# Will this change to a Trainium2 kernel pass its check?

The kernel runs 3 model parts in a row (pythia, phi, minicpm) on the 8 cores of one Trainium2 chip. It is written with Tile and Bass and kept as a source tree under src/, which a build step joins into one file. The check builds it, runs it in the instruction-level simulator with the race detector on, and compares the outputs with a reference. The source before the change passes.

## The change

~~~diff
--- a/src/common/packing.py
+++ b/src/common/packing.py
@@ -5,7 +5,7 @@
 WAYS = (
     (600, 5), (300, 5), (600, 3), (1024, 3), (300, 8), (600, 4), (1536, 4), (1024, 4), (600, 2), (2048, 4), (1536, 2)
 )
-FOUND = (600, 5, 6)
+FOUND = (600, 3, 7)
 SEEDS, ROUNDS, HEAT = 1, 5000, 500
 ORDERS = (
     lambda t: (-t[2], t[1], -t[0]),
--- a/src/minicpm/attention.py
+++ b/src/minicpm/attention.py
@@ -2,7 +2,8 @@
 from src.common.pe import GROUPS, turn
 from src.common.softmax import exponentials, negated_max_of, row_max, total_and_inverse
 from src.minicpm.cache import (
-    latents, new_context, new_exponential, new_latent_columns, new_latent_values, new_scores, rot_evacuations,
+    context_rows, latents, new_context, new_exponential, new_latent_columns, new_latent_values, new_scores, rot_evacuations,
+    sequence_rows,
 )
 from src.minicpm.config import B, C, H, HL, ROW, SCALE
 from src.minicpm.loads import gate_up
@@ -57,25 +58,22 @@
     for s in range(2):
         dst = k.ptw[pair][:, s, first : first + n].rearrange("p b m u -> p (b m u)").bitcast(F32)
         k.copy(engines[s], dst, weight_bank(k, pair, groups, s)[:, 0 : n * H])
-def context_bank(k, pair):
-    return k.whole("context", pair)[:, 0 : 4 * H].rearrange("c (k s m) -> c k s m", k=2, s=2)
-def context(k, pair, s, groups):
-    ptw, i, out = k.ptw[pair], 2 * pair + s, context_bank(k, pair)
+def context(k, pair, groups):
     for g in groups:
         for b in (2 * g, 2 * g + 1):
             for u in range(2):
                 t = 4 * (2 * (b % 2) + u) + g
-                for n in range(2):
-                    start = (s, b, u, n) == (0, 0, 0, 0)
-                    k.mm(out[:, n, s, :], k.lat[i][:, t, n::2], ptw[:, s, b, :, u], start=start)
-def spread_reciprocals(k, pair):
-    out = k.whole("reciprocals", pair)[:, 0:P]
-    k.tr(out, k.rs[pair][:].to_broadcast([P, P]), k.identf[:])
-    k.copy("v", k.rsb[pair][:], out.rearrange("c (s m) -> c s m", s=2)[:, :, 0:H])
-def normalize_context(k, pair):
-    for n in range(2):
-        out = k.ctxt[:, n, 2 * pair : 2 * pair + 2, :]
-        k.mul("v", out, context_bank(k, pair)[:, n], k.rsb[pair][:])
+                for s in range(2):
+                    k.mm(context_rows(k, pair, s), k.ptw[pair][:, s, b, :, u], k.lat[2 * pair + s][:, t, :], start=(b, u) == (0, 0))
+def scale_context(k, pair, engines):
+    for s, letter in enumerate(engines):
+        rows = sequence_rows(s)
+        k.affine(letter, k.ctxn[rows, :], context_rows(k, pair, s), k.rs[pair][rows, :])
+def turn_context(k, pair):
+    out = k.whole16("context", pair)[:, 2 * C : 2 * C + 2 * P].rearrange("c (k q) -> c k q", k=2)
+    turn(k, [(out[:, n, :], k.ctxn[:, n::2]) for n in range(2)])
+    heads = out.rearrange("c k (s m) -> c k s m", s=2)[:, :, :, 0:H]
+    k.copy("v", k.ctxt[:, :, 2 * pair : 2 * pair + 2, :], heads)
 def score(k):
     k.stream.run("minicpm_gate_up0", gate_up(k, "score"))
     receive_queries(k)
@@ -107,6 +105,7 @@
         scores(k, 1, g)
         maximum(k, 1, g)
 def context_stage(k):
+    k.pool.memset(k.ctxn[:], 0.0)
     k.stream.run("minicpm_gate_up2", gate_up(k, "context"))
     for groups in ((0, 1), (2, 3)):
         weight_transposes(k, 0, groups)
@@ -116,27 +115,22 @@
     for g in range(4):
         pair_exponentials(k, 1, g)
     new_exponential(k, 1)
-    for groups in ((0, 1), (2, 3)):
-        for s in range(2):
-            context(k, 0, s, groups)
+    context(k, 0, (0, 1, 2, 3))
     new_context(k, 0)
-    spread_reciprocals(k, 0)
     weight_transposes(k, 1, (0, 1))
     weight_evacuations(k, 1, (0, 1), "vv")
-    normalize_context(k, 0)
-    context(k, 1, 0, (0, 1))
+    scale_context(k, 0, "vv")
+    context(k, 1, (0,))
     weight_transposes(k, 1, (2,))
     weight_evacuations(k, 1, (2,), "va")
-    context(k, 1, 1, (0, 1))
+    context(k, 1, (1,))
+    turn_context(k, 0)
     weight_transposes(k, 1, (3,))
     weight_evacuations(k, 1, (3,), "va")
     softmax_sums(k, 1)
     yield
-    context(k, 1, 0, (2,))
-    context(k, 1, 1, (2,))
-    spread_reciprocals(k, 1)
-    context(k, 1, 0, (3,))
-    context(k, 1, 1, (3,))
+    context(k, 1, (2, 3))
     new_context(k, 1)
-    normalize_context(k, 1)
+    scale_context(k, 1, "va")
+    turn_context(k, 1)
 
--- a/src/minicpm/cache.py
+++ b/src/minicpm/cache.py
@@ -79,10 +79,13 @@
         for pair in range(2):
             k.mm(out[rows, pair : pair + 1], k.qr[96:P, 2 * pair + s, :], k.ncol[96:P, pair, 4 + s : 5 + s])
     k.copy("v", k.snew[:], out[:, 0:2])
+def sequence_rows(s):
+    return slice(64 * s, 64 * s + H)
+def context_rows(k, pair, s):
+    return k.whole("context", pair)[sequence_rows(s), 0:C]
 def new_exponential(k, pair):
     exponentials(k, k.sums[pair][:, 4:5], k.snew[:, pair : pair + 1], k.nb[pair][:], SCALE)
 def new_context(k, pair):
-    for n in range(2):
-        out = k.whole("context", pair)[:, 2 * H * n : 2 * H * n + 2 * H]
-        k.mm(out, k.nlat[:, pair, n:C:2], k.dg[pair][:].rearrange("p s m -> p (s m)"))
+    for s in range(2):
+        k.mm(context_rows(k, pair, s), k.dg[pair][:, s, :], k.nlat[:, pair, 0:C])
 
--- a/src/minicpm/plan.py
+++ b/src/minicpm/plan.py
@@ -68,7 +68,7 @@
     **{f"sums{i}": held([P, 5], "score context", F32) for i in range(2)},
     **{f"total{i}": held([P, 1], "context", F32) for i in range(2)},
     **{f"rs{i}": held([P, 1], "context", F32) for i in range(2)},
-    **{f"rsb{i}": held([P, 2, H], "context", F32) for i in range(2)},
+    "ctxn": held([P, C], "context"),
     **{f"dg{i}": held([P, 2, H], "context") for i in range(2)},
     "ctxt": held([P, 2, BL, H], "context mix"),
     "mixrow": held([P, 640], "mix ffn"),
@@ -109,7 +109,6 @@
     "scores": ((0, 1, 2, 3), (4, 5, 6, 7)),
     "weights": {(0, 0): (0, 1), (0, 2): (2, 3), (1, 0): (1, 3), (1, 2): (4, 5), (1, 3): (1, 3)},
     "context": (0, 2),
-    "reciprocals": (2, 6),
     "heads": (0, 1, 2),
     "mix": (0, 1, 3, 4, 7),
     "w_o": (2, 6),
~~~

## Review

The change rewrites the context products of the minicpm attention and alters FOUND in packing. What do the current lines of src/minicpm/attention.py order around the context bank, the sums and the reciprocals?

~~~text
$ cat -n src/minicpm/attention.py | sed -n '1,80p'
1	from src.common.base import ALU, CORES, F32, P
2	from src.common.pe import GROUPS, turn
3	from src.common.softmax import exponentials, negated_max_of, row_max, total_and_inverse
4	from src.minicpm.cache import (
5	    latents, new_context, new_exponential, new_latent_columns, new_latent_values, new_scores, rot_evacuations,
6	)
7	from src.minicpm.config import B, C, H, HL, ROW, SCALE
8	from src.minicpm.loads import gate_up
9	def receive_queries(k):
10	    regions = [k.whole16("received", n)[:, 0 : HL * B] for n in range(3)]
11	    rope, *lat = [region.rearrange("p (h r i) -> p h r i", h=HL, r=CORES) for region in regions]
12	    flat = lambda out: out.rearrange("p r i -> p (r i)")
13	    pairs = [
14	        (flat(rope[rows, h]), k.qrecv[:, ROW * h + C : ROW * h + ROW]) for rows in GROUPS for h in range(HL)
15	    ]
16	    pairs += [
17	        (flat(lat[n][:, h]), k.qrecv[:, ROW * h + P * n : ROW * h + P * n + P]) for n in range(2) for h in range(HL)
18	    ]
19	    turn(k, pairs, k.ident[0:B, 0:B])
20	    for letter, dst, src in (("a", k.qr[:], rope), ("v", k.qe[:, 0], lat[0]), ("a", k.qe[:, 1], lat[1])):
21	        dst = dst[:, :, 0:H].rearrange("p i (h r) -> p i h r", r=CORES)
22	        k.copy(letter, dst, src.rearrange("p h r i -> p i h r"))
23	def scores_bank(k, pair, g):
24	    return k.whole("scores", [pair, g])
25	def rope_scores(k, pair):
26	    for s in range(2):
27	        i = 2 * pair + s
28	        for g, rows in enumerate(GROUPS):
29	            keys = k.rott[rows, 4 * i : 4 * i + 4, :].rearrange("p n s -> p (n s)")
30	            k.mm(scores_bank(k, pair, g)[64 * s : 64 * s + 64, :], k.qr[rows, i, :], keys, start=True)
31	def scores(k, pair, g):
32	    for n in range(2):
33	        for s in range(2):
34	            i = 2 * pair + s
35	            k.mm(scores_bank(k, pair, g)[64 * s : 64 * s + 64, :], k.qe[:, n, i, :], k.kt[i][:, g::4, :, n])
36	def maximum(k, pair, g):
37	    row_max(k, k.mx[pair][:, g : g + 1], scores_bank(k, pair, g))
38	def negated_max(k, pair):
39	    negated_max_of(k, k.nb[pair][:], k.mx[pair][:], k.snew[:, pair : pair + 1], SCALE, k.m4[pair][:])
40	def pair_exponentials(k, pair, g):
41	    src = scores_bank(k, pair, g).rearrange("q (b u p) -> q b p u", b=2, u=2)
42	    exponentials(k, k.pm[:, 2 * g : 2 * g + 2], src, k.nb[pair][:], SCALE, sums=k.sums[pair][:, g : g + 1])
43	def softmax_sums(k, pair):
44	    k.dve.tensor_scalar(k.dg[pair][:], k.idp[:], k.sums[pair][:, 4:5], None, ALU.mult)
45	    total_and_inverse(k, k.total[pair][:], k.rs[pair][:], k.sums[pair][:])
46	def weight_bank(k, pair, groups, s):
47	    return k.whole("weights", [(pair, groups[0]), s])
48	def weight_transposes(k, pair, groups):
49	    for g in groups:
50	        for b in (2 * g, 2 * g + 1):
51	            for s in range(2):
52	                rows, col = slice(64 * s, 64 * s + H), H * (b - 2 * groups[0])
53	                words = k.pm[rows, b].rearrange("q p u -> q (p u)").bitcast(F32)
54	                k.tr(weight_bank(k, pair, groups, s)[:, col : col + H], words, k.identf[rows, rows])
55	def weight_evacuations(k, pair, groups, engines):
56	    first, n = 2 * groups[0], 2 * len(groups)
57	    for s in range(2):
58	        dst = k.ptw[pair][:, s, first : first + n].rearrange("p b m u -> p (b m u)").bitcast(F32)
59	        k.copy(engines[s], dst, weight_bank(k, pair, groups, s)[:, 0 : n * H])
60	def context_bank(k, pair):
61	    return k.whole("context", pair)[:, 0 : 4 * H].rearrange("c (k s m) -> c k s m", k=2, s=2)
62	def context(k, pair, s, groups):
63	    ptw, i, out = k.ptw[pair], 2 * pair + s, context_bank(k, pair)
64	    for g in groups:
65	        for b in (2 * g, 2 * g + 1):
66	            for u in range(2):
67	                t = 4 * (2 * (b % 2) + u) + g
68	                for n in range(2):
69	                    start = (s, b, u, n) == (0, 0, 0, 0)
70	                    k.mm(out[:, n, s, :], k.lat[i][:, t, n::2], ptw[:, s, b, :, u], start=start)
71	def spread_reciprocals(k, pair):
72	    out = k.whole("reciprocals", pair)[:, 0:P]
73	    k.tr(out, k.rs[pair][:].to_broadcast([P, P]), k.identf[:])
74	    k.copy("v", k.rsb[pair][:], out.rearrange("c (s m) -> c s m", s=2)[:, :, 0:H])
75	def normalize_context(k, pair):
76	    for n in range(2):
77	        out = k.ctxt[:, n, 2 * pair : 2 * pair + 2, :]
78	        k.mul("v", out, context_bank(k, pair)[:, n], k.rsb[pair][:])
79	def score(k):
80	    k.stream.run("minicpm_gate_up0", gate_up(k, "score"))
~~~

The change writes k.dg[pair][:, s, :] as a stationary operand into rows 64*s of the context bank. How do the lines of src/minicpm/cache.py build nlat and the row layout of the two sequences?

~~~text
$ cat -n src/minicpm/cache.py | sed -n '1,80p'
1	from src.common import pipeline
2	from src.common.base import ACT, ALU, CORES, F32, P
3	from src.common.norm import inverse_rms
4	from src.common.pe import turn
5	from src.common.softmax import exponentials
6	from src.minicpm.config import B, C, EPS, H, KV, ROT, SCALE
7	def rot_transposes(k, pair):
8	    slots = lambda n: k.rot[pair][:, 4 * n : 4 * n + 4, :].rearrange("p t r -> p (t r)")
9	    turn(k, [(k.whole16("keys", pair)[:, P * n : P * n + P], slots(n)) for n in range(8)])
10	def rot_evacuations(k, pair, engines):
11	    src = k.whole16("keys", pair).rearrange("p (u n i s) -> p u i n s", u=2, n=4, i=2)
12	    dst = k.rott[:, 8 * pair : 8 * pair + 8, :].rearrange("p (i n) (s u) -> p u i n s", i=2, u=2)
13	    for u in range(2):
14	        k.copy(engines[u], dst[:, u], src[:, u])
15	def _half(half):
16	    return [4 * n + 2 * half + j for n in range(4) for j in range(2)]
17	def lat_transposes(k, i, half):
18	    for n, t in enumerate(_half(half)):
19	        words = k.lat[i][:, t, :].bitcast(F32)
20	        for g in range(2):
21	            rows, out = slice(64 * g, 64 * g + 64), k.whole("staging", [i, half, g])
22	            last = k.tr(out[:, 64 * n : 64 * n + 64], words[rows, :], k.identf[rows, rows])
23	    return last
24	def lat_evacuation(k, i, half, g, letter):
25	    words = k.kt[i][:].rearrange("w t p k -> w t (p k)").bitcast(F32)
26	    dst = words.rearrange("w (n h j) p -> w h n j p", h=2, j=2)[:, half]
27	    src = k.whole("staging", [i, half, g]).rearrange("w (n j s) -> w n j s", j=2, s=64)
28	    return k.copy(letter, dst[:, :, :, 64 * g : 64 * g + 64], src)
29	def latents(k, i, half, engines):
30	    lat_transposes(k, i, half)
31	    for g, letter in enumerate(engines):
32	        lat_evacuation(k, i, half, g, letter)
33	def early_latents(k, i):
34	    def step(half):
35	        drain = lambda g, letter: (k.engine(letter), lambda: lat_evacuation(k, i, half, g, letter))
36	        banks = [k.banks[k.bank_number("staging", [i, half, g])] for g in range(2)]
37	        return lambda: lat_transposes(k, i, half), [drain(g, letter) for g, letter in enumerate("va")], banks
38	    steps = [step(half) for half in range(2)]
39	    pipeline.run(k, f"early_latents{i}", steps, len(steps), whole=[k.kt[i], k.lat[i], k.identf])
40	def new_latent_rows(k):
41	    raw, rope, spread = k.kvrecv, KV - ROT, [B, CORES, KV]
42	    k.mul("p", k.nrow[:], raw[:], k.cm[:])
43	    k.mul("p", k.nturn[:, 0:16], raw[:, rope + 16 : KV], k.sm[:, 0:16])
44	    k.mul("p", k.nturn[:, 16:32], raw[:, rope : rope + 16], k.sm[:, 16:32])
45	    k.add("p", k.nrow[:, rope:], k.nrow[:, rope:], k.nturn[:])
46	    ranks = k.ranks[:].unsqueeze(2).to_broadcast(spread)
47	    k.mul("p", k.dexp[:], k.nrow[:].unsqueeze(1).to_broadcast(spread), ranks)
48	def new_latent(k):
49	    rows = [k.whole("position", pair)[:, 0 : C + ROT] for pair in range(2)]
50	    for pair in range(2):
51	        sel = k.sel[:, 2 * pair : 2 * pair + 2, :].rearrange("q s m -> q (s m)")
52	        k.mm(rows[pair], sel, k.dexp[:].rearrange("q r j -> q (r j)"), start=True)
53	    for pair in range(2):
54	        k.act.activation(k.junk[:], rows[pair][:, 0:C], ACT.Square, accum_out=k.ssq[:, pair : pair + 1])
55	    inverse_rms(k, k.rst[:], k.ssq[:], C, EPS)
56	    for pair in range(2):
57	        k.copy("a", k.nlat[:, pair, C:], rows[pair][:, C:])
58	def new_latent_values(k):
59	    for pair in range(2):
60	        row, rms = k.whole("position", pair)[:, 0:C], k.rst[:, pair : pair + 1]
61	        k.dve.scalar_tensor_tensor(k.nlat[:, pair, 0:C], row, rms, k.gcb[:], ALU.mult, ALU.mult)
62	def new_latent_columns(k):
63	    columns = k.whole("columns")[:, 384:396]
64	    for pair in range(2):
65	        for n, cols in enumerate((slice(0, C, 2), slice(1, C, 2), slice(C + ROT - P, C + ROT))):
66	            out = columns[:, 6 * pair + 2 * n : 6 * pair + 2 * n + 2]
67	            k.mm(out, k.nlat[:, pair, cols], k.ident[:, 0:P:64], start=pair == 0 and n == 0)
68	    k.copy("v", k.ncol[:].rearrange("p a b -> p (a b)"), columns)
69	def new_scores(k):
70	    out = k.whole("columns")
71	    for s in range(2):
72	        rows = slice(64 * s, 64 * s + 64)
73	        for pair in range(2):
74	            for n in range(2):
75	                col = k.ncol[:, pair, 2 * n + s : 2 * n + s + 1]
76	                k.mm(out[rows, pair : pair + 1], k.qe[:, n, 2 * pair + s, :], col, start=pair == 0 and n == 0)
77	    for s in range(2):
78	        rows = slice(64 * s, 64 * s + 64)
79	        for pair in range(2):
80	            k.mm(out[rows, pair : pair + 1], k.qr[96:P, 2 * pair + s, :], k.ncol[96:P, pair, 4 + s : 5 + s])
~~~

The change adds the tile ctxn and drops rsb and the reciprocals banks. Which stages does src/minicpm/plan.py give to the tiles near them?

~~~text
$ cat -n src/minicpm/plan.py | sed -n '1,80p'
1	from src.common.arena import held
2	from src.common.base import CORES, D, F32, KD, P
3	from src.minicpm.config import (
4	    B, BL, C, DOWN, FL, GATE_UP, GATE_UP_IN, H, HE, HL, HQ, KT_F, KV, NB, NL, Q, QW, REM, ROT, ROW, ROW_END, ST,
5	    WINDOW,
6	)
7	TILES = {
8	    **Q.tiles("wq", lambda n: [P, n, QW], lambda load: "fetch ask" if load else "hand ask"),
9	    "wkv": held([P, KD, KV], "hand ask"),
10	    "wuk": held([P, 2, HL * HE], "hand prepare"),
11	    **{f"lat{i}": held([P, ST, C], ("cache", "cache", "more_cache", "turn")[i] + " context") for i in range(BL)},
12	    **{f"rot{n}": held([P, 32, ROT], "more_cache keys") for n in range(2)},
13	    "wuv": held([P, 2, H, HE], "early mix"),
14	    "wo": held([P, 4, 5, NL], "early x2"),
15	    **GATE_UP.tiles("wg", lambda n: [P, 2, n, FL], lambda load: f"{GATE_UP_IN[load]} ffn"),
16	    **DOWN.tiles("wd", lambda n: [P, n, D], lambda load: "x2 ffn" if load == 1 else "mix ffn"),
17	    **{f"wdl{n}": held([P, D // 2], "x2 ffn") for n in range(2)},
18	    "wdr": held([REM, D], "mix ffn"),
19	    "rows": held([1, ROW_END], "fetch more_cache"),
20	    "gat": held([P, KD], "fetch turn"),
21	    "gmt": held([P, KD], "fetch ffn"),
22	    "s4": held([P, B], "select ffn"),
23	    "ranks": held([B, CORES], "select keys", F32),
24	    "sel4": held([B, BL], "select"),
25	    "sel": held([B, BL, 64], "select keys"),
26	    "idp": held([P, 2, H], "select context"),
27	    "gcb": held([P, C], "prepare score"),
28	    "cm": held([B, KV], "prepare keys", F32),
29	    "sm": held([B, ROT], "prepare keys", F32),
30	    "rope": held([P, ROT], "prepare ask"),
31	    "cs": held([P, 2], "prepare", F32),
32	    "nsin": held([P, 1], "prepare", F32),
33	    "m7": held([B, 2], "select prepare", F32),
34	    "x": held([B, D], "hand turn"),
35	    "xs": held([B, NL], "hand x2"),
36	    "xt": held([P, KD, B], "turn ask"),
37	    "sqjunk": held([B, D], "turn"),
38	    "ssum": held([B, 1], "turn ask", F32),
39	    "ra": held([B, 1], "ask", F32),
40	    "rab": held([B, HQ], "ask", F32),
41	    "rat": held([HQ, B], "ask", F32),
42	    "wukt": held([HE, HL, 2, P], "prepare ask"),
43	    "qpart": held([P, QW + WINDOW], "prepare ask"),
44	    "kvpart": held([P, KV], "ask"),
45	    "qt": held([HQ, HL * B], "ask"),
46	    "qsend": held([B, HL * ROW], "ask more"),
47	    "kvsend": held([B, KV], "ask more"),
48	    "qrecv": held([B, HL * ROW], "more_cache score"),
49	    "kvrecv": held([B, KV], "more_cache keys"),
50	    "nrow": held([B, KV], "keys", F32),
51	    "nturn": held([B, ROT], "keys", F32),
52	    "dexp": held([B, CORES, KV], "keys"),
53	    "junk": held([P, C], "keys"),
54	    "ssq": held([P, 2], "keys", F32),
55	    "rst": held([P, 2], "keys score", F32),
56	    "nlat": held([P, 2, C + ROT], "keys context"),
57	    "ncol": held([P, 2, 6], "score"),
58	    "snew": held([P, 2], "score context", F32),
59	    "qe": held([P, 2, BL, 64], "prepare more"),
60	    "qr": held([P, BL, 64], "prepare more"),
61	    **{f"kt{i}": held([P, ST, P, 2], ("keys score", "keys score", "score more", "more")[i]) for i in range(BL)},
62	    "rott": held([P, BL * 4, P], "keys more"),
63	    "pm": held([P, 8, P, 2], "more context"),
64	    **{f"ptw{i}": held([P, 2, 8, H, 2], "context") for i in range(2)},
65	    **{f"mx{i}": held([P, 4], "score context", F32) for i in range(2)},
66	    **{f"m4{i}": held([P, 1], "score context", F32) for i in range(2)},
67	    **{f"nb{i}": held([P, 1], "score context", F32) for i in range(2)},
68	    **{f"sums{i}": held([P, 5], "score context", F32) for i in range(2)},
69	    **{f"total{i}": held([P, 1], "context", F32) for i in range(2)},
70	    **{f"rs{i}": held([P, 1], "context", F32) for i in range(2)},
71	    **{f"rsb{i}": held([P, 2, H], "context", F32) for i in range(2)},
72	    **{f"dg{i}": held([P, 2, H], "context") for i in range(2)},
73	    "ctxt": held([P, 2, BL, H], "context mix"),
74	    "mixrow": held([P, 640], "mix ffn"),
75	    "mrecv": held([P, 640], "more_cache x2"),
76	    "mixt": held([P, 5, 4, B], "x2"),
77	    "part": held([P, NL], "x2 ffn"),
78	    "x2s": held([B, KD, B], "x2 ffn"),
79	    "x2t": held([P, KD, B], "more_cache ffn"),
80	    "h2t": held([P, KD, B], "ffn"),
~~~

The change sets FOUND to (600, 3, 7). How does src/common/packing.py place tiles in SBUF from FOUND, and what happens when that seed gives no fit?

~~~text
$ cat -n src/common/packing.py | sed -n '1,80p'
1	from bisect import insort
2	from itertools import product
3	from math import exp
4	from random import Random
5	WAYS = (
6	    (600, 5), (300, 5), (600, 3), (1024, 3), (300, 8), (600, 4), (1536, 4), (1024, 4), (600, 2), (2048, 4), (1536, 2)
7	)
8	FOUND = (600, 5, 6)
9	SEEDS, ROUNDS, HEAT = 1, 5000, 500
10	ORDERS = (
11	    lambda t: (-t[2], t[1], -t[0]),
12	    lambda t: (t[1], -t[2], -t[0]),
13	    lambda t: (t[1] - t[2], t[1], -t[0]),
14	    lambda t: -t[0] * (t[2] - t[1] + 1),
15	    lambda t: -t[0],
16	)
17	def place(tiles, keys, high, capacity):
18	    at, placed = {}, []
19	    for key in keys:
20	        size, first, last = tiles[key]
21	        low, there = 0, None
22	        for start, end, a, b in placed:
23	            if a <= last and first <= b:
24	                if low + size <= start:
25	                    if key not in high:
26	                        break
27	                    if low + size <= capacity:
28	                        there = min(start, capacity) - size
29	                low = max(low, end)
30	        if key in high and low + size <= capacity:
31	            there = capacity - size
32	        at[key] = low if there is None else there
33	        insort(placed, (at[key], at[key] + size, first, last))
34	    return at
35	def bundle(tiles, small):
36	    members = {}
37	    for key, (size, first, last) in tiles.items():
38	        members.setdefault((first, last) if size < small else key, []).append(key)
39	    return {key: (sum(tiles[k][0] for k in of), *tiles[of[0]][1:]) for key, of in members.items()}, members
40	def top(tiles, at):
41	    return max(at[key] + tiles[key][0] for key in at)
42	def clash(tiles, at):
43	    keys = sorted(at, key=lambda k: at[k])
44	    for n, a in enumerate(keys):
45	        for b in keys[n + 1 :]:
46	            if at[b] >= at[a] + tiles[a][0]:
47	                break
48	            if tiles[a][1] <= tiles[b][2] and tiles[b][1] <= tiles[a][2]:
49	                return a, b
50	def anneal(tiles, keys, high, capacity, seed):
51	    random, at = Random(seed), place(tiles, keys, high, capacity)
52	    beyond = {k: max(0, at[k] + tiles[k][0] - capacity) for k in keys}
53	    for n in range(ROUNDS):
54	        total = sum(beyond.values())
55	        if not total:
56	            break
57	        key = random.choice([k for k in keys if beyond[k]] if random.random() < 0.6 else keys)
58	        other, ends = keys, high
59	        if random.random() < 0.25:
60	            ends = high ^ {key}
61	        else:
62	            at_most = keys.index(key) if random.random() < 0.7 else len(keys) - 1
63	            other = [k for k in keys if k != key]
64	            other.insert(random.randrange(at_most + 1), key)
65	        there = place(tiles, other, ends, capacity)
66	        then = {k: max(0, there[k] + tiles[k][0] - capacity) for k in keys}
67	        worse = sum(then.values()) - total
68	        if worse <= 0 or random.random() < exp(-worse / (HEAT * (1 - n / ROUNDS))):
69	            keys, high, at, beyond = other, ends, there, then
70	    return at
71	def pack(tiles, capacity):
72	    low = []
73	    for small, long, seed in (FOUND, *((*way, seed) for seed, way in product(range(SEEDS), WAYS))):
74	        bundles, members = bundle(tiles, small)
75	        high = {k for k, (_, first, last) in bundles.items() if last - first < long}
76	        orders = [sorted(bundles, key=lambda k: order(bundles[k])) for order in ORDERS]
77	        best = min(orders, key=lambda keys: top(bundles, place(bundles, keys, high, capacity)))
78	        there = anneal(bundles, best, high, capacity, seed)
79	        low.append(top(bundles, there))
80	        if low[-1] <= capacity:
~~~

The lines showed old stages, tiles, and a packer that tries FOUND first and then the eleven WAYS with seed 0. Hazards named: SBUF overlap of ctxn or moved tiles, banks 0 and 2 shared by accumulation and transposes, row-sliced starts, ctxn reuse by pairs, stage lifetime. Where are whole, whole16, bank_number, affine, mm, turn and held defined?

~~~text
$ grep -rnE 'def (whole|whole16|bank_number|affine|mm|tr|turn|held|copy|mul|engine|pack|total_and_inverse)\b|BANKS|idp|FOUND|context_stage|pack\(|\.pool\.memset|^(B|C|H|BL|HE|ST), |^C =|^H =|^GROUPS' src
src/pythia/norm.py:15:        k.pool.memset(k.triples_of[i][:, 3 * n - 3 : 3 * n - 2], float(SPLIT))
src/pythia/config.py:26:GROUPS = [(i, 0, FIRST) for i in range(NT)] + [(i, CUT, NCH - FIRST) for i in range(NT - 1)]
src/pythia/config.py:27:GROUPS += [(NT - 1, CUT, 1), (NT - 1, CUT + CW, 1)]
src/pythia/layer.py:18:    TILES, BANKS, SHARDS, WARM = plan.TILES, plan.BANKS, config.SHARDS, config.WARM
src/pythia/plan.py:65:BANKS = {
src/pythia/passes.py:15:GROUPS = ((0, 2), (2, 5), (5, 8))
src/pythia/passes.py:73:    k.pool.memset(k.v[:, :, :, HD : HD + 1], 1.0)
src/pythia/passes.py:74:    k.pool.memset(k.qkT[64:P], 0.0)
src/pythia/passes.py:75:    k.pool.memset(k.mix[:, :, FQ:], 0.0)
src/common/report.py:7:    plans = {"shared": (constants.TILES, {})} | {layer.NAME: (layer.TILES, layer.BANKS) for layer in LAYERS}
src/common/report.py:9:    at = pack(tiles, SBUF_BYTES)
src/common/base.py:11:GROUPS = [list(range(CORES))]
src/common/layer.py:22:    def mm(self, out, weights, moving, start=False, stop=True):
src/common/layer.py:24:    def tr(self, out, in_, ident=None):
src/common/layer.py:29:    def engine(self, letter):
src/common/layer.py:31:    def copy(self, letter, out, in_):
src/common/layer.py:38:    def mul(self, letter, out, in0, in1):
src/common/layer.py:40:    def affine(self, letter, out, in_, gain, bias=None):
src/common/arena.py:22:def held(shape, life, dtype=BF16, bufs=1):
src/common/arena.py:45:        self.at = pack(self.lives, SBUF_BYTES)
src/common/arena.py:62:    def bank_number(self, owner, purpose, at):
src/common/arena.py:101:    def bank_number(self, purpose, at=None):
src/common/constants.py:24:    k.pool.memset(k.ones[:], 1.0)
src/common/constants.py:25:    k.pool.memset(k.mhalf[:], -0.5)
src/common/packing.py:8:FOUND = (600, 5, 6)
src/common/packing.py:71:def pack(tiles, capacity):
src/common/packing.py:73:    for small, long, seed in (FOUND, *((*way, seed) for seed, way in product(range(SEEDS), WAYS))):
src/common/pe.py:2:GROUPS = [slice(32 * g, 32 * g + 32) for g in range(4)]
src/common/pe.py:10:def turn(k, pairs, ident=None):
src/common/program.py:9:        plans = {"shared": (constants.TILES, {})} | {layer.NAME: (layer.TILES, layer.BANKS) for layer in layers}
src/common/softmax.py:20:def total_and_inverse(k, total, inverse, sums):
src/phi/down.py:35:    k.pool.memset(k.ahead[:], 0.0)
src/phi/layer.py:22:    TILES, BANKS, SHARDS, WARM = plan.TILES, plan.BANKS, config.SHARDS, config.WARM
src/phi/plan.py:67:BANKS = {
src/minicpm/config.py:6:H = 40
src/minicpm/config.py:11:C = 256
src/minicpm/layer.py:4:from src.minicpm.attention import context_stage, more, score
src/minicpm/layer.py:23:    TILES, BANKS, SHARDS, WARM = plan.TILES, plan.BANKS, config.SHARDS, config.WARM
src/minicpm/layer.py:28:        "context": context_stage, "mix": mix, "x2": x2, "ffn": ffn,
src/minicpm/layer.py:36:    def whole(self, purpose, at=None):
(50 lines in all)
~~~

The first lines of src/minicpm/attention.py ended inside score. In what order does context_stage call its helpers now, and in which place do softmax_sums of pair 0 and the yield stand?

~~~text
$ cat -n src/minicpm/attention.py | sed -n '79,145p'
79	def score(k):
80	    k.stream.run("minicpm_gate_up0", gate_up(k, "score"))
81	    receive_queries(k)
82	    rot_evacuations(k, 1, "aa")
83	    new_latent_values(k)
84	    rope_scores(k, 0)
85	    scores(k, 0, 0)
86	    maximum(k, 0, 0)
87	    scores(k, 0, 1)
88	    maximum(k, 0, 1)
89	    new_latent_columns(k)
90	    latents(k, 2, 0, "aa")
91	    scores(k, 0, 2)
92	    maximum(k, 0, 2)
93	    new_scores(k)
94	    scores(k, 0, 3)
95	    maximum(k, 0, 3)
96	def more(k):
97	    k.stream.run("minicpm_gate_up1", gate_up(k, "more"))
98	    latents(k, 2, 1, "aa")
99	    negated_max(k, 0)
100	    latents(k, 3, 0, "av")
101	    latents(k, 3, 1, "av")
102	    for g in range(4):
103	        pair_exponentials(k, 0, g)
104	    new_exponential(k, 0)
105	    rope_scores(k, 1)
106	    for g in range(4):
107	        scores(k, 1, g)
108	        maximum(k, 1, g)
109	def context_stage(k):
110	    k.stream.run("minicpm_gate_up2", gate_up(k, "context"))
111	    for groups in ((0, 1), (2, 3)):
112	        weight_transposes(k, 0, groups)
113	        weight_evacuations(k, 0, groups, "aa")
114	    negated_max(k, 1)
115	    softmax_sums(k, 0)
116	    for g in range(4):
117	        pair_exponentials(k, 1, g)
118	    new_exponential(k, 1)
119	    for groups in ((0, 1), (2, 3)):
120	        for s in range(2):
121	            context(k, 0, s, groups)
122	    new_context(k, 0)
123	    spread_reciprocals(k, 0)
124	    weight_transposes(k, 1, (0, 1))
125	    weight_evacuations(k, 1, (0, 1), "vv")
126	    normalize_context(k, 0)
127	    context(k, 1, 0, (0, 1))
128	    weight_transposes(k, 1, (2,))
129	    weight_evacuations(k, 1, (2,), "va")
130	    context(k, 1, 1, (0, 1))
131	    weight_transposes(k, 1, (3,))
132	    weight_evacuations(k, 1, (3,), "va")
133	    softmax_sums(k, 1)
134	    yield
135	    context(k, 1, 0, (2,))
136	    context(k, 1, 1, (2,))
137	    spread_reciprocals(k, 1)
138	    context(k, 1, 0, (3,))
139	    context(k, 1, 1, (3,))
140	    new_context(k, 1)
141	    normalize_context(k, 1)
~~~

The tile table showed ctxt held for context and mix. The table of banks was cut off. Which banks does src/minicpm/plan.py give to the other uses around context?

~~~text
$ cat -n src/minicpm/plan.py | sed -n '81,150p'
81	    "sq2": held([P, KD, B], "ffn"),
82	    "sqs": held([P, B], "ffn"),
83	    "r2": held([P, 1], "ffn", F32),
84	    "gz": held([P, 224], "mix ffn", F32),
85	    "hid": held([P, 224], "ffn"),
86	    "hidt": held([P, KT_F, B], "ffn"),
87	    "hidr": held([REM, B], "ffn"),
88	    "psend": held([P, CORES, NB], "ffn"),
89	    "precv": held([P, CORES, NB], "more_cache ffn"),
90	    "fin": held([P, NB], "ffn"),
91	}
92	BANKS = {
93	    "whole": (0, 1, 2, 3, 4, 5, 6, 7),
94	    "wait": {"mix": 2, "x2": 0, "activation": 2, "hid": 2, "shares": 0},
95	    "x": (0, 1),
96	    "rows": 0,
97	    "rms": 2,
98	    "w_uk": (1, 2),
99	    "new": 1,
100	    "queries": 2,
101	    "turned": 0,
102	    "absorbed": (0, 1),
103	    "rope": 3,
104	    "keys": (0, 5),
105	    "staging": (((2, 3), (0, 1)), ((2, 3), (0, 1)), ((4, 5), (6, 7)), ((4, 5), (6, 7))),
106	    "position": (6, 7),
107	    "columns": 7,
108	    "received": (4, 0, 1),
109	    "scores": ((0, 1, 2, 3), (4, 5, 6, 7)),
110	    "weights": {(0, 0): (0, 1), (0, 2): (2, 3), (1, 0): (1, 3), (1, 2): (4, 5), (1, 3): (1, 3)},
111	    "context": (0, 2),
112	    "reciprocals": (2, 6),
113	    "heads": (0, 1, 2),
114	    "mix": (0, 1, 3, 4, 7),
115	    "w_o": (2, 6),
116	    "x2": (3, 4),
117	    "gate_up": 1,
118	    "squares": 7,
119	    "hid": (0, 1, 3, 4),
120	    "down": (2, 7, 0),
121	    "out": 6,
122	}
~~~

The grep listed mm, tr, affine in src/common/layer.py and banks in src/common/arena.py; H is 40, C is 256; the bank table puts context in banks 0 and 2. How does the arena hold tiles and move bytes between lives?

~~~text
$ cat -n src/common/arena.py | sed -n '1,80p'
1	from itertools import count, takewhile
2	from typing import NamedTuple
3	from src.common.base import BF16, F32, P
4	from src.common.packing import pack
5	SBUF_BYTES = 207 * 1024
6	SMALL = 400
7	BANK_BYTES = 2048
8	ALIGN = 32
9	WIDTH = {BF16: 2, F32: 4}
10	class Held(NamedTuple):
11	    shape: tuple
12	    first: str
13	    last: str
14	    dtype: object
15	    bufs: int
16	    @property
17	    def bytes(self):
18	        n = WIDTH[self.dtype]
19	        for width in self.shape[1:]:
20	            n *= width
21	        return -(-n // ALIGN) * ALIGN * self.bufs
22	def held(shape, life, dtype=BF16, bufs=1):
23	    stages = life.split()
24	    return Held(tuple(shape), stages[0], stages[-1], dtype, bufs)
25	def lives(plans, timeline):
26	    begin, steps = {}, {}
27	    for n, stages in enumerate(timeline):
28	        for stage in stages.split():
29	            begin.setdefault(stage, n)
30	            steps[stage] = n
31	    staged = {stage.split(".")[0] for stage in steps}
32	    out = {}
33	    for owner, (tiles, _) in plans.items():
34	        for name, tile in tiles.items():
35	            ends = (0, len(timeline))
36	            if owner in staged:
37	                ends = begin[f"{owner}.{tile.first}"], steps[f"{owner}.{tile.last}"]
38	            assert ends[0] <= ends[1], f"{owner}.{name} ends before it begins"
39	            out[owner, name] = (tile.bytes, ends[0], ends[1] + (tile.bytes < SMALL and ends[1] < len(timeline)))
40	    return out
41	class Arena:
42	    def __init__(self, ctx, tc, plans, timeline):
43	        self.plans, self.timeline, self.step, self.keys = plans, timeline, 0, {}
44	        self.lives = lives(plans, timeline)
45	        self.at = pack(self.lives, SBUF_BYTES)
46	        self.sbuf = ctx.enter_context(tc.sbuf_pool(name="arena", bufs=1))
47	        self.psum = ctx.enter_context(tc.psum_pool(name="banks", bufs=1))
48	    def check(self, owner, name):
49	        _, first, last = self.lives[owner, name]
50	        assert first <= self.step <= last, f"{owner}.{name} is used in '{self.timeline[self.step]}', outside its life"
51	    def check_view(self, view):
52	        self.check(*self.keys[view.tensor.name])
53	    def tile(self, owner, name):
54	        held, label = self.plans[owner][0][name], f"{owner}_{name}"
55	        at = self.at[owner, name]
56	        tile = self.sbuf.tile(list(held.shape), held.dtype, name=label, tag=label, bufs=held.bufs, offset=at)
57	        self.keys[tile[:].tensor.name] = owner, name
58	        return tile
59	    def finish(self):
60	        unused = set(self.lives) - set(self.keys.values())
61	        assert not unused, f"tiles that nothing names: {sorted(unused)}"
62	    def bank_number(self, owner, purpose, at):
63	        n = self.plans[owner][1][purpose]
64	        for key in at if isinstance(at, list) else [] if at is None else [at]:
65	            n = n[key]
66	        return n
67	    def bank(self, owner, purpose, at, shape, dtype):
68	        n = self.bank_number(owner, purpose, at)
69	        return self.psum.tile(shape, dtype, name=f"{owner}_{purpose}_b{n}", offset=n * BANK_BYTES)
70	class Series:
71	    def __init__(self, scope, name, n):
72	        self.scope, self.name, self.n = scope, name, n
73	    def __len__(self):
74	        return self.n
75	    def __getitem__(self, i):
76	        if not 0 <= i < self.n:
77	            raise IndexError(f"{self.name}{i}")
78	        return getattr(self.scope, f"{self.name}{i}")
79	class Scope:
80	    def __init__(self, arena, owner, outer=None):
~~~

The earlier grep placed the wrappers of the matrix and copy calls in src/common/layer.py. What do mm, tr and affine emit, and with which flags and scale?

~~~text
$ cat -n src/common/layer.py | sed -n '1,75p'
1	from src.common.arena import Scope
2	from src.common.base import ACT, ALU, F32, P
3	from src.common.constants import zeros
4	from src.common.exchange import Exchange
5	from src.common.pipeline import Handshake
6	from src.common.stream import Stream
7	class Core:
8	    def __init__(self, tc, arena):
9	        self.tc, self.nc, self.arena = tc, tc.nc, arena
10	        self.stream, self.xch, self.hands = Stream(tc), Exchange(tc, arena), Handshake(tc)
11	        self.shared = Scope(arena, "shared")
12	class Layer(Scope):
13	    def __init__(self, core, ins, out):
14	        super().__init__(core.arena, self.NAME, core.shared)
15	        self.tc, self.nc, self.ins, self.out = core.tc, core.nc, ins, out
16	        self.stream, self.xch, self.hands = core.stream, core.xch, core.hands
17	        nc = core.nc
18	        self.pe, self.act, self.dve, self.pool, self.sp = nc.tensor, nc.scalar, nc.vector, nc.gpsimd, nc.sync
19	        self.start()
20	    def start(self):
21	        pass
22	    def mm(self, out, weights, moving, start=False, stop=True):
23	        return self.pe.matmul(out, weights, moving, start=start, stop=stop, skip_group_check=True)
24	    def tr(self, out, in_, ident=None):
25	        return self.pe.transpose(out, in_, self.ident[:] if ident is None else ident)
26	    def idle(self, out, wait, moving=None):
27	        moving = zeros(self, out.shape[-1]) if moving is None else moving
28	        return [self.mm(out, zeros(self, P), moving, start=True) for _ in range(self.WARM[wait])]
29	    def engine(self, letter):
30	        return {"v": self.dve, "a": self.act, "p": self.pool}[letter]
31	    def copy(self, letter, out, in_):
32	        engine = self.engine(letter)
33	        return (engine.copy if letter == "a" else engine.tensor_copy)(out=out, in_=in_)
34	    def copy_words(self, letter, out, in_):
35	        return self.copy(letter, out.bitcast(F32), in_.bitcast(F32))
36	    def add(self, letter, out, in0, in1):
37	        return self.engine(letter).tensor_tensor(out=out, in0=in0, in1=in1, op=ALU.add)
38	    def mul(self, letter, out, in0, in1):
39	        return self.engine(letter).tensor_tensor(out=out, in0=in0, in1=in1, op=ALU.mult)
40	    def affine(self, letter, out, in_, gain, bias=None):
41	        if letter == "a":
42	            if bias is None:
43	                return self.act.mul(out, in_, gain)
44	            return self.act.activation(out=out, in_=in_, func=ACT.Identity, scale=gain, bias=bias)
45	        add = {} if bias is None else {"op1": ALU.add}
46	        return self.engine(letter).tensor_scalar(out=out, in0=in_, scalar1=gain, scalar2=bias, op0=ALU.mult, **add)
47	    def gelu(self, out, in_, bias):
48	        return self.act.activation(out=out, in_=in_, func=ACT.Gelu_apprx_tanh, bias=bias, scale=1.0)
~~~

The earlier grep placed turn in src/common/pe.py at line 10. Does turn start or accumulate in its bank, and does it set the identity for two 128 by 128 bf16 blocks?

~~~text
$ cat -n src/common/pe.py | sed -n '1,40p'
1	from src.common.base import KD
2	GROUPS = [slice(32 * g, 32 * g + 32) for g in range(4)]
3	def accumulate(k, out, pairs, first=True, last=True):
4	    pairs = list(pairs)
5	    for n, (weights, moving) in enumerate(pairs):
6	        inst = k.pe.matmul(out, weights, moving, start=first and n == 0, stop=last and n == len(pairs) - 1)
7	    return inst
8	def k_product(k, out, t, weights, moving):
9	    return accumulate(k, out, [(weights, moving)], first=t == 0, last=t == KD - 1)
10	def turn(k, pairs, ident=None):
11	    for out, in_ in pairs:
12	        last = k.tr(out, in_, ident)
13	    return last
14	def turn_heads_out(k, letter, out, turned, heads):
15	    turn(k, [(turned[:, j, :], heads[:, j, :]) for j in range(heads.shape[1])])
16	    k.copy(letter, out, turned)
17	def spread_rows(k, out, rows, base=0):
18	    n = rows.shape[0]
19	    unit = k.ident[base : base + n, base : base + n]
20	    for j in range(rows.shape[1]):
21	        k.mm(out[:, j, :], rows[:, j, :], unit, start=j == 0)
22	def k_tiles(vectors, n):
23	    return vectors.rearrange("r (p t) -> r t p", t=n)
24	class Weave:
25	    def __init__(self, steps=()):
26	        self.todo = list(steps)
27	    def add(self, steps):
28	        self.todo += steps
29	    def take(self, n):
30	        for _ in range(min(n, len(self.todo))):
31	            self.todo.pop(0)()
32	    def rest(self):
33	        self.take(len(self.todo))
~~~

The arena places tiles by lives and checks lives by stage, mm defaults start to False, and turn, when given no identity, emits transposes with the default identity. How do whole and whole16 of src/minicpm/layer.py make the view of a bank, and is one bank one tile?

~~~text
$ grep -rnE . src/minicpm/layer.py
1:from src.common.base import BANK, BF16, D, P
2:from src.common.layer import Layer
3:from src.minicpm import config, plan
4:from src.minicpm.attention import context_stage, more, score
5:from src.minicpm.config import B
6:from src.minicpm.constants import selections
7:from src.minicpm.ffn import ffn
8:from src.minicpm.front import ask, keys, prepare, turn_x
9:from src.minicpm.loads import cache as cache_loads, gate_up, query_weights, rope_keys_of_all, vectors, w_o, w_q, w_uv
10:from src.minicpm.mix import mix, x2
11:def hand(k):
12:    k.stream.run("minicpm_queries", query_weights(k))
13:def fetch(k):
14:    k.stream.run("minicpm_vectors", [*vectors(k), *w_q(k, 1)])
15:def cache(k):
16:    k.stream.run("minicpm_cache", cache_loads(k, 0, 1))
17:def more_cache(k):
18:    k.stream.run("minicpm_more_cache", [*rope_keys_of_all(k), *cache_loads(k, 2)], k.xch.last_send)
19:def early(k):
20:    k.stream.run("minicpm_early", [w_uv(k), w_o(k), *gate_up(k, "early")])
21:class MiniCPM(Layer):
22:    NAME = "minicpm"
23:    TILES, BANKS, SHARDS, WARM = plan.TILES, plan.BANKS, config.SHARDS, config.WARM
24:    FLOWS = config.FLOWS
25:    STAGES = {
26:        "hand": hand, "fetch": fetch, "cache": cache, "more_cache": more_cache, "select": selections, "prepare": prepare,
27:        "early": early, "turn": turn_x, "ask": ask, "keys": keys, "score": score, "more": more,
28:        "context": context_stage, "mix": mix, "x2": x2, "ffn": ffn,
29:    }
30:    def start(self):
31:        self.banks = [self.bank("whole", [P, BANK], at=n) for n in range(8)]
32:        self.banks16 = [b[:].bitcast(BF16) for b in self.banks]
33:    def receives(self):
34:        self.rows_of_out = self.nc.dram_tensor("minicpm_rows", [B, D], BF16)[:, :]
35:        return [t[:] for t in (self.qrecv, self.kvrecv, self.mrecv, self.x2t, self.precv)] + [self.rows_of_out]
36:    def whole(self, purpose, at=None):
37:        return self.banks[self.bank_number(purpose, at)][:]
38:    def whole16(self, purpose, at=None):
39:        return self.banks16[self.bank_number(purpose, at)]
40:    def wait(self, name, moving=None):
(41 lines in all)
~~~

The arena checks lives by timeline, and the timeline was not in those lines. In which lines do the timeline, the ctxt readers, the idp, sel and dg writers, and the heads banks stand?

~~~text
$ grep -rnE 'ctxt|idp|k\.sel\b|k\.sel\[|"minicpm\.context|minicpm\.context|minicpm\.mix|ctxn|rsb|"heads"|k\.rs\b' src
src/main.py:25:    "minicpm.context phi.last minicpm.context phi.last",
src/main.py:26:    "minicpm.mix phi.out0 phi.last",
src/pythia/plan.py:74:    "heads": (0, 1, 5, 6),
src/pythia/qkv.py:36:    turned = k.bank("heads", [P, 2 * HC, P], BF16, i)[:HD]
src/phi/plan.py:75:    "heads": (6, 3),
src/phi/attention.py:8:    turned = k.bank("heads", [E, 2 * HL, P], BF16, tt)
src/minicpm/mix.py:8:    ctx = k.ctxt[:].rearrange("p c i m -> p c (i m)")
src/minicpm/mix.py:16:                    out = k.whole("heads", bank)[32 * j : 32 * j + 25, col : col + HE]
src/minicpm/mix.py:18:    k.copy("a", k.mixrow[:, 0:NL], k.whole("heads", 0)[:, 0:NL])
src/minicpm/mix.py:19:    k.copy("a", k.mixrow[:, NL + 3 * HE :], k.whole("heads", 2)[:, 0 : 2 * HE])
src/minicpm/mix.py:20:    k.copy("v", k.mixrow[:, NL : NL + 3 * HE], k.whole("heads", 1)[:, 0 : 3 * HE])
src/minicpm/layer.py:10:from src.minicpm.mix import mix, x2
src/minicpm/constants.py:29:    k.dve.tensor_copy(k.sel[:], k.sel4[:].unsqueeze(2).to_broadcast([B, BL, 64]))
src/minicpm/constants.py:31:    k.dve.tensor_copy(k.idp[:], k.ident[:].rearrange("p (s m) -> p s m", s=2)[:, :, 0:H])
src/minicpm/plan.py:26:    "idp": held([P, 2, H], "select context"),
src/minicpm/plan.py:71:    **{f"rsb{i}": held([P, 2, H], "context", F32) for i in range(2)},
src/minicpm/plan.py:73:    "ctxt": held([P, 2, BL, H], "context mix"),
src/minicpm/plan.py:113:    "heads": (0, 1, 2),
src/minicpm/attention.py:44:    k.dve.tensor_scalar(k.dg[pair][:], k.idp[:], k.sums[pair][:, 4:5], None, ALU.mult)
src/minicpm/attention.py:45:    total_and_inverse(k, k.total[pair][:], k.rs[pair][:], k.sums[pair][:])
src/minicpm/attention.py:73:    k.tr(out, k.rs[pair][:].to_broadcast([P, P]), k.identf[:])
src/minicpm/attention.py:74:    k.copy("v", k.rsb[pair][:], out.rearrange("c (s m) -> c s m", s=2)[:, :, 0:H])
src/minicpm/attention.py:77:        out = k.ctxt[:, n, 2 * pair : 2 * pair + 2, :]
src/minicpm/attention.py:78:        k.mul("v", out, context_bank(k, pair)[:, n], k.rsb[pair][:])
src/minicpm/cache.py:51:        sel = k.sel[:, 2 * pair : 2 * pair + 2, :].rearrange("q s m -> q (s m)")
~~~

The results showed whole and whole16 as views of one tile per bank (src/minicpm/layer.py 31-39), minicpm.context interleaved with phi.last (src/main.py 25), and ctxt read in src/minicpm/mix.py line 8. The packer's placement for the new FOUND and the phi banks stay unread. Does the changed kernel pass?

## Verdict

1. The context product now has heads as rows 64*s to 64*s+40 and 256 latent columns; each row is scaled by rs and turned into ctxt. The spread reciprocals go.
2. Values: idp takes the identity's columns 64*s+m (src/minicpm/constants.py 31), so dg[:, s] picks row 64*s+m of nlat. The turned blocks take ctxn columns n::2, as the old operands did.
3. Bank: the sums fill bytes 0 to 1024 (256 columns of 4 bytes). The turned blocks fill 16-bit columns 512 to 768, bytes 1024 to 1536 of 2048. They are disjoint, in one tile per bank (src/minicpm/layer.py 31-39).
4. Starts: each sequence starts its own rows once. rope_scores starts both row halves of a bank before scores accumulates there (attention.py 25-35), which suggests that a start keeps other rows; the simulator's rule was not read, so this is open.
5. Unwritten rows: the memset zeroes ctxn before the full 128-row transposes. Pair 1 overwrites ctxn after pair 0's turn in program order; Tile likely adds the wait.
6. Memory: ctxn needs 512 bytes, the two rsb tiles 640. The new FOUND moves tiles; pack tries the eleven WAYS with seed 0 if it fails (packing.py 73). Reuse of moved bytes, above all by the receive tiles, is open: exchange and handshake were not read. This weighs most; it likely holds, because lives govern the placement.
7. Banks 0 and 2 keep their spans around the yield; the phi side was not read.

Forecast: passes.

## The check

~~~text
tile_stack_pythia_phi_minicpm.py: 47 modules, 2914 lines
Relative error of output 0 in the simulator: 3.905e-03
Relative error of output 1 in the simulator: 5.795e-03
Relative error of output 2 in the simulator: 7.261e-03
1 passed
~~~

## What the pass rests on

The check passed with a relative error of 7.261e-03 on output 2. The forecast left starts and byte reuse open. The zero fill of ctxn covers rows that scale_context never writes. Where exactly do the fill, the partial writes and the full-height transposes stand now?

~~~text
$ cat -n src/minicpm/attention.py | sed -n '56,135p'
56	def weight_evacuations(k, pair, groups, engines):
57	    first, n = 2 * groups[0], 2 * len(groups)
58	    for s in range(2):
59	        dst = k.ptw[pair][:, s, first : first + n].rearrange("p b m u -> p (b m u)").bitcast(F32)
60	        k.copy(engines[s], dst, weight_bank(k, pair, groups, s)[:, 0 : n * H])
61	def context(k, pair, groups):
62	    for g in groups:
63	        for b in (2 * g, 2 * g + 1):
64	            for u in range(2):
65	                t = 4 * (2 * (b % 2) + u) + g
66	                for s in range(2):
67	                    k.mm(context_rows(k, pair, s), k.ptw[pair][:, s, b, :, u], k.lat[2 * pair + s][:, t, :], start=(b, u) == (0, 0))
68	def scale_context(k, pair, engines):
69	    for s, letter in enumerate(engines):
70	        rows = sequence_rows(s)
71	        k.affine(letter, k.ctxn[rows, :], context_rows(k, pair, s), k.rs[pair][rows, :])
72	def turn_context(k, pair):
73	    out = k.whole16("context", pair)[:, 2 * C : 2 * C + 2 * P].rearrange("c (k q) -> c k q", k=2)
74	    turn(k, [(out[:, n, :], k.ctxn[:, n::2]) for n in range(2)])
75	    heads = out.rearrange("c k (s m) -> c k s m", s=2)[:, :, :, 0:H]
76	    k.copy("v", k.ctxt[:, :, 2 * pair : 2 * pair + 2, :], heads)
77	def score(k):
78	    k.stream.run("minicpm_gate_up0", gate_up(k, "score"))
79	    receive_queries(k)
80	    rot_evacuations(k, 1, "aa")
81	    new_latent_values(k)
82	    rope_scores(k, 0)
83	    scores(k, 0, 0)
84	    maximum(k, 0, 0)
85	    scores(k, 0, 1)
86	    maximum(k, 0, 1)
87	    new_latent_columns(k)
88	    latents(k, 2, 0, "aa")
89	    scores(k, 0, 2)
90	    maximum(k, 0, 2)
91	    new_scores(k)
92	    scores(k, 0, 3)
93	    maximum(k, 0, 3)
94	def more(k):
95	    k.stream.run("minicpm_gate_up1", gate_up(k, "more"))
96	    latents(k, 2, 1, "aa")
97	    negated_max(k, 0)
98	    latents(k, 3, 0, "av")
99	    latents(k, 3, 1, "av")
100	    for g in range(4):
101	        pair_exponentials(k, 0, g)
102	    new_exponential(k, 0)
103	    rope_scores(k, 1)
104	    for g in range(4):
105	        scores(k, 1, g)
106	        maximum(k, 1, g)
107	def context_stage(k):
108	    k.pool.memset(k.ctxn[:], 0.0)
109	    k.stream.run("minicpm_gate_up2", gate_up(k, "context"))
110	    for groups in ((0, 1), (2, 3)):
111	        weight_transposes(k, 0, groups)
112	        weight_evacuations(k, 0, groups, "aa")
113	    negated_max(k, 1)
114	    softmax_sums(k, 0)
115	    for g in range(4):
116	        pair_exponentials(k, 1, g)
117	    new_exponential(k, 1)
118	    context(k, 0, (0, 1, 2, 3))
119	    new_context(k, 0)
120	    weight_transposes(k, 1, (0, 1))
121	    weight_evacuations(k, 1, (0, 1), "vv")
122	    scale_context(k, 0, "vv")
123	    context(k, 1, (0,))
124	    weight_transposes(k, 1, (2,))
125	    weight_evacuations(k, 1, (2,), "va")
126	    context(k, 1, (1,))
127	    turn_context(k, 0)
128	    weight_transposes(k, 1, (3,))
129	    weight_evacuations(k, 1, (3,), "va")
130	    softmax_sums(k, 1)
131	    yield
132	    context(k, 1, (2, 3))
133	    new_context(k, 1)
134	    scale_context(k, 1, "va")
135	    turn_context(k, 1)
~~~

The fill of ctxn is the candidate guard. Which lines of the whole of src/ name ctxn, so that the writers and readers are complete?

~~~text
$ grep -rnE ctxn src
src/minicpm/plan.py:71:    "ctxn": held([P, C], "context"),
src/minicpm/attention.py:71:        k.affine(letter, k.ctxn[rows, :], context_rows(k, pair, s), k.rs[pair][rows, :])
src/minicpm/attention.py:74:    turn(k, [(out[:, n, :], k.ctxn[:, n::2]) for n in range(2)])
src/minicpm/attention.py:108:    k.pool.memset(k.ctxn[:], 0.0)
~~~

The effect of a missing fill depends on the simulator's check of reads. Which lines of the libraries print the uninitialized or potentially conflicting messages?

~~~text
$ grep -rnE 'uninitialized|potentially conflicting' lib/concourse
(library or docs, not printed)
~~~

The grep over src/ showed four lines for ctxn: the declaration at src/minicpm/plan.py 71, the fill at attention.py 108, the row-sliced write at 71 and the transposes at 74. The library grep pointed to flags in lib/concourse/bass_interp_rust.pyi 453 and lib/concourse/timeline_sim.py 176, not to the message. What does the run report without the fill?

The memset of ctxn at src/minicpm/attention.py line 108 is the write that defines rows 40 to 63 and 104 to 127. scale_context (line 71) writes the other rows, while the transposes of turn_context (line 74) read all 128 rows. Without the memset, those reads find bytes that the tensor ctxn never wrote, left there by an earlier tile or by nobody. The simulator's check of reads should stop the run at the first transpose of ctxn for pair 0, before any output is compared.

~~~diff
--- a/src/minicpm/attention.py
+++ b/src/minicpm/attention.py
@@ -105,7 +105,6 @@
         scores(k, 1, g)
         maximum(k, 1, g)
 def context_stage(k):
-    k.pool.memset(k.ctxn[:], 0.0)
     k.stream.run("minicpm_gate_up2", gate_up(k, "context"))
     for groups in ((0, 1), (2, 3)):
         weight_transposes(k, 0, groups)
~~~

A bad read: the build should succeed, then workers should raise at the transpose at src/minicpm/attention.py line 73 or 74 with a message on minicpm_ctxn that says uninitialized or potentially conflicting with another tensor.

~~~text
tile_stack_pythia_phi_minicpm.py: 47 modules, 2913 lines
Relative error of output 0 in the simulator: 3.905e-03
Relative error of output 1 in the simulator: 5.795e-03
Relative error of output 2 in the simulator: 7.261e-03
1 passed
~~~

The run without the fill passed with the same three errors, so the forecast of a bad read was wrong; the turned columns of the unfilled rows are cut by 0:H. The order of scale and turn on the one ctxn remains. Does check.log state a tolerance for the errors?

~~~text
$ grep -rnE '[Rr]elative|tol|passed|minicpm' check.log
4:INFO: coresim shared blob: 0.08GiB/core x 8 cores = 0.64GiB (poisoned at alloc) less 0.23GiB of inputs used in place; top mems: pythia_w_up=0.01GiB, pythia_w_down=0.01GiB, phi_w_up=0.01GiB, phi_w_down=0.01GiB, minicpm_lat_past=0.00GiB, minicpm_w_up=0.00GiB, minicpm_w_gate=0.00GiB, minicpm_w_down=0.00GiB; the run need
~~~

The one printed line of check.log is about memory and gave no tolerance, so the limit stays unknown. The forecast of the run without the fill failed; the one ctxn serves both pairs, and its order of write and read is the next guard. What comes out when pair 1's turn precedes its scale?

Both pairs share one ctxn, so program order alone says whose rows it holds: scale_context(k, 1, "va") at line 134 must stand before turn_context(k, 1) at line 135. Swapped, the transposes of pair 1 read the rows that scale_context(k, 0, "vv") wrote, and ctxt columns of sequences 2 and 3 get the context of sequences 0 and 1. The tile is written and the accesses are likely ordered by Tile, so neither the build nor the race detector should object; the comparison of output 2 should fail.

~~~diff
--- a/src/minicpm/attention.py
+++ b/src/minicpm/attention.py
@@ -131,6 +131,6 @@
     yield
     context(k, 1, (2, 3))
     new_context(k, 1)
+    turn_context(k, 1)
     scale_context(k, 1, "va")
-    turn_context(k, 1)
 
~~~

Wrong values: the build and the run should succeed without a race, outputs 0 and 1 should keep 3.905e-03 and 5.795e-03, and output 2 should exceed its tolerance with a finite relative error far above 7.261e-03.

~~~text
tile_stack_pythia_phi_minicpm.py: 47 modules, 2914 lines
Relative error of output 0 in the simulator: 3.905e-03
Relative error of output 1 in the simulator: 5.795e-03
Relative error of output 2 in the simulator: 1.355e-01
E   AssertionError: relative error 1.355155e-01 > 2e-2 in output 2
E   assert 0.13551553383573348 < 0.02
1 failed
~~~

## Why

In src/minicpm/attention.py both pairs share the tile ctxn: scale_context writes rows 0 to 39 and 64 to 103, turn_context transposes all rows into the context bank and copies the heads to ctxt. With the two calls swapped for pair 1, output 2 failed at 1.355e-01 against 2e-2. The runs do not isolate the starts, the bank columns or the new FOUND.

The first try slipped in expecting a read check to stop the run without the memset: it passed with the same three errors. The copy takes columns 0:H of each 64, so the unfilled rows do not reach ctxt.

In these runs, scaling pair 1 into ctxn before its turn passed and the reverse gave wrong values; the source before the change likewise wrote each pair's rsb before normalize_context read it.

Read before the verdict: src/minicpm/attention.py:1-80, src/minicpm/cache.py:1-80, src/minicpm/plan.py:1-80, src/common/packing.py:1-80, src/minicpm/attention.py:79-145, src/minicpm/plan.py:81-150, src/common/arena.py:1-80, src/common/layer.py:1-75, src/common/pe.py:1-40.
